# Will this change to a Trainium2 kernel pass its check?

The kernel runs 4 model parts in a row (aimv2, gmlpb, mamba370, rnnt) on the 8 cores of one Trainium2 chip. It is written with Tile and Bass and kept as a source tree under src/, which a build step joins into one file. The check builds it, runs it in the instruction-level simulator with the race detector on, and compares the outputs with a reference. The source before the change passes.

## The change

~~~diff
--- a/src/aimv2/attention.py
+++ b/src/aimv2/attention.py
@@ -9,7 +9,7 @@
 from src.common.lanes import Steps
 from src.common.pe import warm
 from src.common.section import behind, finished, section
-from src.gmlpb.position import pad, permute
+from src.gmlpb.position import Turn, pad, permute
 WEIGHTS = {1: "k", 2: "q", 5: "v"}
 FRONT = ("SQ0", "SQ1", "RT0", "SC0", "RT1", "T0", "SC1", "T1", "D0", "SQ2", "Wk", "D1", "RT2", "SC2", "k0a", "SQ3", "T2", "Wq", "RT3", "Ek0a",
          "D2", "q0a", "SC3", "SQ5", "T3", "Eq0a", "SQ4", "D3", "RT4", "SQ6", "SC4", "k0b", "SC5", "Ek0b", "T4", "SQ7", "q0b", "SQ8", "D4",
@@ -73,12 +73,18 @@
         padded = pad(k, nc.gpsimd, k.pool, "recv2")
         k.pool.hold(nc.gpsimd)
         permute(k, range(4, 8))
+        permuted = k.pool.n
         s.need(nc.gpsimd, "SC9")
         own = own_rows(k, own_lane, pid)
         run(BACK)
-        warm(k, k.bank[0], 12)
+        turn = Turn(k)
+        k.pool.hold(nc.tensor, permuted)
+        turn.tiles(k.bank[0:4], 4)
+        warm(k, k.bank[4], 12)
+        turned = [turn.copy(*at) for at in ((nc.vector, k.dve), (nc.scalar, k.act)) * 2]
         s.need(nc.gpsimd, "V9", "q2")
         permute(k, range(4))
+        finished(k, "wposT", *turned[2:])
         finished(k, "send1a", s.at["PD1"])
         finished(k, "send1b", s.at["PD2"])
         finished(k, "recv2", (k.pool, padded))
--- a/src/aimv2/dense.py
+++ b/src/aimv2/dense.py
@@ -23,7 +23,7 @@
         k.stream.issue("wpg")
         ready = [own.last_turn(k.bank[6])]
         own.root()
-        turn.tiles(k.bank[4:6])
+        turn.tiles(k.bank[4:6], 0)
         for lane, c in ready:
             lane.hold(nc.tensor, c)
         gate_up.ahead(k, 0, (k.bank[0], k.bank[1]))
@@ -47,17 +47,14 @@
         nc.scalar.preload_act_table_set(LN_EXP)
         k.act(nc.scalar.activation(k["hf"][:], k["hdt"][:, 1, :], ACT.Exp))
         copied[0].hold(nc.tensor, copied[1])
-        k.dve.hold(nc.tensor, ready)
+        k.dve.hold(nc.tensor, ready[-2])
         halves = [(k.bank[b], slice(256 * i, 256 * i + 256)) for i, b in enumerate((0, 4))]
-        counts = [first_sums(k, 0, bank, cols=cols) for bank, cols in halves]
-        turn.tiles([k.bank[b] for b in (5, 7, 3, 6)])
+        counts = [first_sums(k, 0, bank, cols=cols, late=(gate_up.GROUPS[-1][0], ready[-1])) for bank, cols in halves]
         sums = gate_up.later(k, 0, (k.bank[1], k.bank[2]))
         ready = dense_in.norm_in(k, [lambda i=i, h=h: first_out(k, 0, *h, counts[i]) for i, h in enumerate(halves)], k.bank[4])
         k.stream.issue("down11")
         nc.scalar.preload_act_table_set(GELU)
         left = gate_up.later_out(k, 0, (k.bank[1], k.bank[2]), sums)
-        for engine, lane in ((nc.scalar, k.act), (nc.scalar, k.act), (nc.vector, k.dve), (nc.vector, k.dve)):
-            copied = turn.copy(engine, lane)
         k.io[0].hold(nc.tensor, rows)
         k.io[0].hold(nc.vector, rows)
         done = dense_in.second_half(k, ready, [k.bank[b] for b in (0, 4, 1)], left)
@@ -68,11 +65,10 @@
         finished(k, "gvn", (k.dve, send))
         nc.scalar.preload_act_table_set(GELU)
         banks = [k.bank[b] for b in (3, 6, 7, 5)]
-        copied[0].hold(nc.tensor, copied[1])
         k.act.hold(nc.tensor, done[0])
         counts = dense_in.first_half(k, banks)
         k.act.hold(nc.tensor, done[2])
-        turn.tiles(k.bank[0:2])
+        turn.tiles(k.bank[0:2], 2)
         sums = gate_up.later(k, 1, (k.bank[2], k.bank[4]))
         order_positions(k)
         dense_in.gelu_first(k, counts, banks)
--- a/src/aimv2/down.py
+++ b/src/aimv2/down.py
@@ -1,9 +1,11 @@
 from src.common.dims import ABC, ALU, D
 from src.common.section import finished
 TILES = 22
-def first_sums(k, n, bank, lo=0, hi=TILES, cols=slice(0, 512)):
+def first_sums(k, n, bank, lo=0, hi=TILES, cols=slice(0, 512), late=(TILES, 0)):
     nc = k.nc
     for f in range(lo, hi):
+        if f == late[0]:
+            k.dve.hold(nc.tensor, late[1])
         k.stream.ready(nc.tensor, f"down{n}{f // 8}")
         last = nc.tensor.matmul(bank[0:ABC, cols], k["hid"][:, f, 0:ABC], k[f"down{n}{f // 8}"][:, f % 8, cols], start=f == 0, stop=f == TILES - 1)
     return k.pe(last)
--- a/src/aimv2/gate_up.py
+++ b/src/aimv2/gate_up.py
@@ -66,5 +66,5 @@
         sg_read[g] = dve(nc.vector.tensor_tensor(hid[:, f0:f0 + cnt, 0:width], sg, view[1], ALU.mult))
         banks.give((act, c), (dve, sg_read[g]))
         behind(g)
-    return dve.n
+    return [sg_read[g] for g in range(len(GROUPS))]
 
--- a/src/gmlpb/dense_out.py
+++ b/src/gmlpb/dense_out.py
@@ -11,12 +11,13 @@
         gate = k["uT"][:].rearrange("p (c q) t -> p q c t", q=2)
         k.stream.ready(nc.tensor, "wout0", "wout1")
         for q in range(2):
-            if q:
-                dve.hold(nc.sync, c)
-                k.stream.issue("rin1")
-            c = dve(nc.vector.tensor_tensor(prod[:, 8 * q:8 * q + 8], k[f"recv3_{q}"][:], gate[:, q], ALU.mult))
-            dve.hold(nc.tensor, c)
             for core in range(8):
+                if core % 4 == 0:
+                    half = slice(core, core + 4)
+                    dve.hold(nc.tensor, dve(nc.vector.tensor_tensor(prod[:, 8 * q + core:8 * q + core + 4], k[f"recv3_{q}"][:, half], gate[:, q, half], ALU.mult)))
+                    if q == core == 0:
+                        dve.hold(nc.sync)
+                        k.stream.issue("rin1")
                 u = 2 * core + q
                 nc.tensor.matmul(k.bank[5][0:ABC, :], prod[:, 8 * q + core, :], k[f"wout{u // 8}"][:, u % 8, :], start=u == 0, stop=False)
         row = slice(96, 97)
--- a/src/gmlpb/position.py
+++ b/src/gmlpb/position.py
@@ -14,15 +14,14 @@
             k.stream.release(name, k.pool, c)
 class Turn:
     def __init__(self, k):
-        self.k, self.done, self.open = k, 0, []
-    def tiles(self, banks):
+        self.k, self.open = k, []
+    def tiles(self, banks, first):
         k = self.k
-        for bank in banks:
-            ps, t = bank[:].bitcast(BF16)[0:ABC, 0:768].rearrange("p (c t) -> p c t", c=8), self.done
+        for t, bank in enumerate(banks, first):
+            ps = bank[:].bitcast(BF16)[0:ABC, 0:768].rearrange("p (c t) -> p c t", c=8)
             for c in range(8):
                 last = k.nc.tensor.transpose(ps[:, c], k[f"wpp{t}"][:, c, :], k["ident"][0:ABC, 0:ABC])
             self.open.append((t, ps, k.pe(last)))
-            self.done += 1
     def copy(self, engine, lane):
         k = self.k
         t, ps, count = self.open.pop(0)
~~~

## Review

The change moves the Turn transposes and copies of four of the eight tiles from dense.py into attention.py. Which files does src/ hold?

~~~text
$ wc -l src/*
     1 src/NAME
    78 src/aimv2/attend.py
    87 src/aimv2/attention.py
     8 src/aimv2/config.py
    87 src/aimv2/dense.py
    32 src/aimv2/down.py
    69 src/aimv2/gate_up.py
    31 src/aimv2/loads.py
    44 src/aimv2/norm.py
    48 src/aimv2/plan.py
    61 src/aimv2/project.py
    43 src/aimv2/qkv.py
    40 src/aimv2/scores.py
   206 src/build.py
    19 src/common/arena.py
    42 src/common/consts.py
    10 src/common/dims.py
    22 src/common/exchange.py
    36 src/common/kit.py
    42 src/common/lanes.py
    15 src/common/norms.py
    40 src/common/outputs.py
    40 src/common/pe.py
    27 src/common/section.py
    44 src/common/stream.py
    43 src/common/vectors.py
     2 src/gmlpb/config.py
    74 src/gmlpb/dense_in.py
    47 src/gmlpb/dense_out.py
    33 src/gmlpb/loads.py
    25 src/gmlpb/plan.py
    31 src/gmlpb/position.py
    36 src/gmlpb/spatial.py
    26 src/main.py
     4 src/mamba370/config.py
    33 src/mamba370/link.py
    12 src/mamba370/loads.py
    52 src/mamba370/mix.py
    73 src/mamba370/own.py
    46 src/mamba370/plan.py
    48 src/mamba370/project.py
    97 src/mamba370/sequence.py
    55 src/mamba370/steps.py
    26 src/mamba370/weights.py
     1 src/rnnt/config.py
    19 src/rnnt/drive.py
    55 src/rnnt/last.py
    14 src/rnnt/loads.py
    70 src/rnnt/loop.py
   100 src/rnnt/mlp.py
    23 src/rnnt/plan.py
    40 src/schedule.py
  2257 total
~~~

The change calls Turn from attention.py, so the whole back part of that file matters. Which instructions stand around the new calls, and what does run do there?

~~~text
$ cat -n src/aimv2/attention.py | sed -n '1,80p'
1	from src.aimv2.attend import Attend
2	from src.aimv2.config import TILES
3	from src.aimv2.loads import gain, own_rows, qkv_weight, x_tile
4	from src.aimv2.norm import Norm
5	from src.aimv2.qkv import Heads
6	from src.aimv2.scores import Scores
7	from src.common import consts, vectors
8	from src.common.dims import LN_EXP
9	from src.common.lanes import Steps
10	from src.common.pe import warm
11	from src.common.section import behind, finished, section
12	from src.gmlpb.position import pad, permute
13	WEIGHTS = {1: "k", 2: "q", 5: "v"}
14	FRONT = ("SQ0", "SQ1", "RT0", "SC0", "RT1", "T0", "SC1", "T1", "D0", "SQ2", "Wk", "D1", "RT2", "SC2", "k0a", "SQ3", "T2", "Wq", "RT3", "Ek0a",
15	         "D2", "q0a", "SC3", "SQ5", "T3", "Eq0a", "SQ4", "D3", "RT4", "SQ6", "SC4", "k0b", "SC5", "Ek0b", "T4", "SQ7", "q0b", "SQ8", "D4",
16	         "T5", "Eq0b", "RT6", "M0_0", "SC6", "V0", "D5", "SC7", "T6", "M1_0", "R0_0", "D6", "SQ9", "V1", "T7", "RT8", "M2_0", "R1_0", "V2",
17	         "D7", "SC8", "M3_0", "R2_0", "SC9", "T8", "R3_0", "k1", "D8", "Ek1", "T9", "D9", "M0_1", "R0_1", "V3", "M1_1", "R1_1", "EV0", "V4",
18	         "M2_1", "R2_1", "V5", "M3_1", "R3_1", "k2", "Ek2", "V6", "M0_2", "R0_2", "M1_2", "R1_2", "V7", "M2_2", "R2_2", "M3_2", "R3_2",
19	         "EV1", "q1", "CL0", "CP0", "Eq1")
20	BACK = ("S0_0", "CN0", "S0_1", "B0_0", "B0_1", "M4_0", "X0_0", "R4_0", "V8", "X0_1", "M5_0", "R5_0", "V9", "S0_2", "EV2", "B0_2", "M6_0",
21	        "X0_2", "R6_0", "P0_0", "S0_3", "M7_0", "B0_3", "R7_0", "P0_1", "X0_3", "M4_1", "R4_1", "S0_4", "B0_4", "M5_1", "R5_1", "X0_4",
22	        "P0_2", "M6_1", "R6_1", "P0_3", "M7_1", "R7_1", "P0_4", "M4_2", "R4_2", "M5_2", "R5_2", "q2", "Eq2", "M6_2", "R6_2", "M7_2", "R7_2",
23	        "S1_0", "S1_1", "CL1", "M8_0", "CP1", "CN1", "NA0", "R8_0", "PL0", "B1_0", "PD0", "B1_1", "X1_0", "M9_0", "R9_0", "X1_1", "S1_2",
24	        "B1_2", "M8_1", "R8_1", "P1_0", "X1_2", "M9_1", "R9_1", "P1_1", "S1_3", "B1_3", "M8_2", "R8_2", "X1_3", "P1_2", "M9_2", "R9_2",
25	        "CL2", "S1_4", "B1_4", "P1_3", "CP2", "X1_4", "CN2", "S2_0", "P1_4", "B2_0", "X2_0", "NA1", "S2_1", "B2_1", "X2_1", "S2_2", "B2_2",
26	        "PL1", "X2_2", "PD1", "P2_0", "S2_3", "B2_3", "P2_1", "X2_3", "S2_4", "B2_4", "P2_2", "X2_4", "P2_3", "P2_4", "NA2", "PL2", "PD2")
27	def attention(k):
28	    nc = k.nc
29	    with section(k, "aimv2_attention"):
30	        s = Steps(k)
31	        norm, heads, scores = Norm(k, s), Heads(k, s), Scores(k, s, (6, 7))
32	        attend = Attend(k, s, scores)
33	        nc.scalar.preload_act_table_set(LN_EXP)
34	        ready = consts.first(k)
35	        ga, w, own_lane, vector_lane = k.io[TILES], dict(zip("kqv", k.io[TILES + 1:TILES + 4])), k.io[TILES + 4], k.io[TILES + 5]
36	        for i in range(TILES):
37	            x_tile(k, i)
38	            if i == 0:
39	                gain(k, ga)
40	            if i in WEIGHTS:
41	                qkv_weight(k, WEIGHTS[i], w[WEIGHTS[i]])
42	        k.stream.issue("up4")
43	        k.pool.hold(nc.tensor, ready)
44	        k.pool.hold(nc.scalar, ready)
45	        k.pool.hold(nc.vector, ready)
46	        warm(k, k.bank[7], 8)
47	        ga.hold(nc.gpsimd)
48	        s.mark("ga", k.pool, nc.gpsimd.tensor_copy(k["ga"][:], k["garows"][:]))
49	        heads.scale("v", w["v"], nc.gpsimd, k.pool)
50	        steps = {"SQ": norm.square, "RT": norm.root, "SC": norm.scale, "T": norm.turn, "D": norm.drain, "V": heads.values, "EV": heads.values_out,
51	                 "M": scores.rows, "R": scores.reduce, "CL": scores.close, "CP": scores.spread, "CN": scores.spread_out,
52	                 "S": attend.score, "B": attend.bias, "X": attend.weights, "P": attend.product, "NA": attend.normalize, "PL": attend.turn, "PD": attend.place}
53	        def run(names):
54	            for name in names:
55	                if name[0] == "W":
56	                    heads.scale(name[1], w[name[1]], nc.vector, k.dve)
57	                elif name[0] in "kq":
58	                    heads.project(name)
59	                elif name[0:2] in ("Ek", "Eq"):
60	                    heads.project_out(name[1:])
61	                else:
62	                    kind = name.rstrip("0123456789_")
63	                    steps[kind](*[int(n) for n in name[len(kind):].split("_")])
64	        pid = nc.gpsimd.partition_id()
65	        rows = vectors.load(k, vector_lane, pid)
66	        run(FRONT)
67	        s.need(nc.gpsimd, "SQ7")
68	        k.pool.hold(nc.gpsimd)
69	        k.pool(nc.gpsimd.memset(k["v"][:, :, 128:129], 1.0))
70	        k.pool.hold(nc.tensor)
71	        consts.rest(k)
72	        k.pool.hold(nc.gpsimd)
73	        padded = pad(k, nc.gpsimd, k.pool, "recv2")
74	        k.pool.hold(nc.gpsimd)
75	        permute(k, range(4, 8))
76	        s.need(nc.gpsimd, "SC9")
77	        own = own_rows(k, own_lane, pid)
78	        run(BACK)
79	        warm(k, k.bank[0], 12)
80	        s.need(nc.gpsimd, "V9", "q2")
~~~

The change edits Turn in position.py to take the first tile number. What do pad, permute and Turn.copy read and write, and which tiles do they name?

~~~text
$ cat -n src/gmlpb/position.py | sed -n '1,80p'
1	from src.common.dims import A, AB, ABC, BF16
2	def pad(k, engine, lane, name):
3	    return lane(engine.memset(k[name][ABC:128], 0.0))
4	def permute(k, tiles):
5	    g = k.nc.gpsimd
6	    for t in tiles:
7	        name = f"wp{t // 4}"
8	        k.stream.ready(g, name)
9	        src, out = k[name][:, t % 4, :], k[f"wpp{t}"]
10	        g.tensor_copy(out[:, :, 0:A].rearrange("p c (i j) -> p c i j", i=10), src[:, 0:480].rearrange("p (i c j) -> p c i j", i=10, c=8))
11	        g.tensor_copy(out[:, :, A:AB], src[:, 480:512].rearrange("p (c r) -> p c r", c=8))
12	        c = k.pool(g.tensor_copy(out[:, :, AB:ABC], src[:, 512:768].rearrange("p (c r) -> p c r", c=8)))
13	        if t % 4 == 3:
14	            k.stream.release(name, k.pool, c)
15	class Turn:
16	    def __init__(self, k):
17	        self.k, self.done, self.open = k, 0, []
18	    def tiles(self, banks):
19	        k = self.k
20	        for bank in banks:
21	            ps, t = bank[:].bitcast(BF16)[0:ABC, 0:768].rearrange("p (c t) -> p c t", c=8), self.done
22	            for c in range(8):
23	                last = k.nc.tensor.transpose(ps[:, c], k[f"wpp{t}"][:, c, :], k["ident"][0:ABC, 0:ABC])
24	            self.open.append((t, ps, k.pe(last)))
25	            self.done += 1
26	    def copy(self, engine, lane):
27	        k = self.k
28	        t, ps, count = self.open.pop(0)
29	        k.pe.hold(engine, count)
30	        copy = engine.copy if engine is k.nc.scalar else engine.tensor_copy
31	        return lane, lane(copy(k["wposT"][0:ABC, :, ABC * t:ABC * t + ABC], ps))
~~~

The change removes one turn.tiles call and four copies from dense.py. In which order do the remaining calls run, and which Turn object do they use?

~~~text
$ cat -n src/aimv2/dense.py | sed -n '1,80p'
1	from src.aimv2 import gate_up
2	from src.aimv2.down import first_out, first_sums
3	from src.aimv2.project import Own
4	from src.common import vectors
5	from src.common.dims import ACT, GELU, LN_EXP, SILU
6	from src.common.section import finished, section
7	from src.gmlpb import dense_in
8	from src.gmlpb.loads import constants, order_positions
9	from src.gmlpb.position import Turn, pad
10	from src.mamba370 import weights
11	ISSUE = {1: "down01", 2: "win1", 4: "win2", 5: "win0"}
12	def dense(k):
13	    nc = k.nc
14	    with section(k, "aimv2_dense"):
15	        own, turn = Own(k), Turn(k)
16	        rows = constants(k, k.io[0])
17	        k.stream.issue("wzv")
18	        own.last_sums()
19	        own.sums(0)
20	        own.last_root()
21	        c = own.sums(1)
22	        k.pe.hold(nc.sync, c)
23	        k.stream.issue("wpg")
24	        ready = [own.last_turn(k.bank[6])]
25	        own.root()
26	        turn.tiles(k.bank[4:6])
27	        for lane, c in ready:
28	            lane.hold(nc.tensor, c)
29	        gate_up.ahead(k, 0, (k.bank[0], k.bank[1]))
30	        ready += own.turn((k.bank[7], k.bank[6]))
31	        gate_up.ahead(k, 1, (k.bank[2], k.bank[3]))
32	        k.stream.take(nc.vector)
33	        nc.scalar.preload_act_table_set(SILU)
34	        for _ in range(2):
35	            copied = turn.copy(nc.scalar, k.act)
36	        def behind(g):
37	            if g == 0:
38	                vectors.turn(k, k.bank[6:8])
39	                pad(k, nc.vector, k.dve, "wposT")
40	            if g in ISSUE:
41	                k.stream.issue(ISSUE[g])
42	            if g == 1:
43	                weights.halves(k)
44	            if 2 <= g <= 4:
45	                weights.fold(k, g - 2)
46	        ready = gate_up.gate_up(k, ready, behind)
47	        nc.scalar.preload_act_table_set(LN_EXP)
48	        k.act(nc.scalar.activation(k["hf"][:], k["hdt"][:, 1, :], ACT.Exp))
49	        copied[0].hold(nc.tensor, copied[1])
50	        k.dve.hold(nc.tensor, ready)
51	        halves = [(k.bank[b], slice(256 * i, 256 * i + 256)) for i, b in enumerate((0, 4))]
52	        counts = [first_sums(k, 0, bank, cols=cols) for bank, cols in halves]
53	        turn.tiles([k.bank[b] for b in (5, 7, 3, 6)])
54	        sums = gate_up.later(k, 0, (k.bank[1], k.bank[2]))
55	        ready = dense_in.norm_in(k, [lambda i=i, h=h: first_out(k, 0, *h, counts[i]) for i, h in enumerate(halves)], k.bank[4])
56	        k.stream.issue("down11")
57	        nc.scalar.preload_act_table_set(GELU)
58	        left = gate_up.later_out(k, 0, (k.bank[1], k.bank[2]), sums)
59	        for engine, lane in ((nc.scalar, k.act), (nc.scalar, k.act), (nc.vector, k.dve), (nc.vector, k.dve)):
60	            copied = turn.copy(engine, lane)
61	        k.io[0].hold(nc.tensor, rows)
62	        k.io[0].hold(nc.vector, rows)
63	        done = dense_in.second_half(k, ready, [k.bank[b] for b in (0, 4, 1)], left)
64	        nc.scalar.preload_act_table_set(LN_EXP)
65	        c = dense_in.norm_second(k, done)
66	        ready = dense_in.rstd_second(k, c)
67	        send = dense_in.scale_second(k, ready)
68	        finished(k, "gvn", (k.dve, send))
69	        nc.scalar.preload_act_table_set(GELU)
70	        banks = [k.bank[b] for b in (3, 6, 7, 5)]
71	        copied[0].hold(nc.tensor, copied[1])
72	        k.act.hold(nc.tensor, done[0])
73	        counts = dense_in.first_half(k, banks)
74	        k.act.hold(nc.tensor, done[2])
75	        turn.tiles(k.bank[0:2])
76	        sums = gate_up.later(k, 1, (k.bank[2], k.bank[4]))
77	        order_positions(k)
78	        dense_in.gelu_first(k, counts, banks)
79	        gelued = k.act.n
80	        for _ in range(2):
~~~

Turn.copy writes wposT, and the new code writes tiles 4 to 7 inside attention. Hazards: (a) wposT bytes shared with attention tensors, (b) banks 0 to 4 against attend and scores, (c) pool, act or dve counts, (d) late hold of hid, (e) lost bank holds in dense, (f) rin1 issued early. Where does the gmlpb plan place wposT and its neighbours?

~~~text
$ cat -n src/gmlpb/plan.py | sed -n '1,25p'
1	from src.common.arena import EXTRA, RECV
2	from src.common.arena import WORK as W
3	from src.common.dims import ABC, BF16, CORES, F32
4	from src.gmlpb.config import DIM, HALF, T
5	WPP = [W + 12352, W + 13888, W + 16640, W + 18176, *(EXTRA + 1536 * i for i in range(4))]
6	PLAN = {
7	    **{f"wpp{i}": (WPP[i], [ABC, CORES, ABC], BF16) for i in range(8)},
8	    "y1": (W + 15552, [ABC, DIM], BF16),
9	    "wposT": (W + 20480, [128, CORES, T], BF16),
10	    "gs": (W + 41728, [ABC, HALF], BF16),
11	    "bs": (W + 44800, [ABC, HALF], BF16),
12	    "brow": (W + 47872, [128, HALF], BF16),
13	    "gxn": (W + 50976, [ABC, DIM], BF16),
14	    "ghT": (W + 52000, [128, 4, ABC], BF16),
15	    "gstats": (W + 52768, [ABC, 32], F32),
16	    "gv": (W + 52896, [ABC, HALF], BF16),
17	    "send3_0": (W + 52896, [ABC, CORES, ABC], BF16),
18	    "send3_1": (W + 54432, [ABC, CORES, ABC], BF16),
19	    "prod": (W + 55968, [ABC, 16, ABC], BF16),
20	    "gvn": (W + 59040, [ABC, HALF], BF16),
21	    "uT": (W + 62112, [ABC, 16, ABC], BF16),
22	    "recv2": (RECV + 2560, [128, CORES, 192], BF16),
23	    "recv3_0": (RECV + 5632, [ABC, CORES, ABC], BF16),
24	    "recv3_1": (RECV + 7168, [ABC, CORES, ABC], BF16),
25	}
~~~

wposT may share bytes with attention tensors. Which tensors does the aimv2 plan place, and where?

~~~text
$ cat -n src/aimv2/plan.py | sed -n '1,48p'
1	from src.aimv2.config import DIM, T, TILES
2	from src.common.arena import CONST, EXTRA, RECV
3	from src.common.arena import WORK as W
4	from src.common.dims import ABC, BF16, D, F32, OWN
5	XN, PT = 4, 8
6	PLAN = {
7	    "hT": (W, [128, 8, T], BF16),
8	    "wqkv": (W + 20480, [128, 3, 8, 128], BF16),
9	    "qT": (W + 26624, [128, T], BF16),
10	    "kT": (W + 29184, [128, T], BF16),
11	    "v": (W + 31744, [128, 10, 132], BF16),
12	    "garows": (W + 34400, [128, 8], BF16),
13	    "ga": (W + 34400 + 256, [128, 8], F32),
14	    "stats1": (W + 34688, [128, 2, 16], F32),
15	    "junk": (W + 34816, [128, DIM], BF16),
16	    "squares": (W + 31744, [128, DIM], BF16),
17	    **{f"xn{i}": (W + 36864 + 2048 * i, [128, DIM], BF16) for i in range(XN)},
18	    **{f"xt{i}": (W + 45056 + 2048 * i, [128, DIM], BF16) for i in range(TILES)},
19	    **{f"pT{i}": (W + 38912 + 1024 * i, [128, 512], BF16) for i in range(PT)},
20	    "diag": (W + 47104, [128, 4, 128], BF16),
21	    "nmb0": (W + 48128, [128, 512], BF16),
22	    "nmb1": (W + 49152, [128, 512], BF16),
23	    "mixn": (W + 50176, [128, 4, 128], BF16),
24	    "send1a": (RECV + 14848, [128, 8, ABC], BF16),
25	    "send1b": (EXTRA + 6144, [128, 8, D], BF16),
26	    "mx": (CONST + 5216, [128, 10, 4], F32),
27	    "nm": (CONST + 5376, [128, 10], F32),
28	    "rinv": (CONST + 5440, [128, 12], F32),
29	    "recv1a": (RECV, [128, 8, ABC], BF16),
30	    "recv1b": (RECV + 1536, [128, 8, D], BF16),
31	    "x1_0": (W, [ABC, DIM], F32),
32	    "x1_1": (W + 4096, [128, 512], F32),
33	    "h2_0": (W + 6144, [ABC, DIM], BF16),
34	    "h2_1": (W + 8192, [128, 512], BF16),
35	    "h2T": (W + 9216, [128, 8, OWN], BF16),
36	    "y0_0": (W + 12352, [ABC, DIM], BF16),
37	    "y0_1": (W + 14400, [128, 512], BF16),
38	    "stats2": (W + 15424, [128, 16], F32),
39	    "hid": (W + 32768, [128, 22, OWN], BF16),
40	    "sg0": (W + 39808, [128, 3, OWN], BF16),
41	    "sg1": (W + 40768, [128, 3, OWN], BF16),
42	    "dth": (W + 15488, [128, 5, D], BF16),
43	    "dpart": (W + 55968, [128, 5, D], F32),
44	    "xo_0": (W + 59136, [ABC, DIM], BF16),
45	    "xo_1": (W + 61184, [128, 512], BF16),
46	    "gm_0": (W + 62208, [ABC, DIM], BF16),
47	    "gm_1": (W + 64256, [128, 512], BF16),
48	}
~~~

The gmlpb plan places wposT at W + 20480, where the aimv2 plan has wqkv, qT, kT and perhaps v of attention. The earlier lines did not show what finished and behind do, and the change calls finished for wposT with two entries, one dve and one act. Does section.py check or wait on anything with them?

~~~text
$ cat -n src/common/section.py | sed -n '1,27p'
1	from contextlib import contextmanager
2	@contextmanager
3	def section(k, name):
4	    for lane in k.lanes:
5	        lane.restart()
6	    k.stream.restart()
7	    k.used, k.early, done = {}, {}, {}
8	    with k.tc.tile_critical(name=name, done=done):
9	        yield
10	        ends = [(lane, lane.n) for lane in k.lanes if lane.n and lane not in k.loose]
11	        for tensor_name, tensor in k.used.items():
12	            for lane, count in k.early.get(tensor_name, ends):
13	                done.setdefault((lane.sem, count), []).append(tensor[:])
14	        for lane in k.lanes:
15	            if lane.n:
16	                done.setdefault((lane.sem, lane.n), [])
17	    k.used = None
18	def finished(k, names, *at):
19	    for n in [names] if isinstance(names, str) else names:
20	        k.early[n] = at
21	def behind(k):
22	    t = k["scrap"]
23	    k.dve(k.nc.vector.memset(t[0:1, 0:1], 0.0))
24	    k.act(k.nc.scalar.copy(t[32:33, 0:1], k["eps"][32:33, :]))
25	    if k.pool.n:
26	        k.pool.hold(k.nc.gpsimd)
27	        k.pool(k.nc.gpsimd.memset(t[64:65, 0:1], 0.0))
~~~

The earlier lines show attend.product, normalize, turn and place as the last steps of BACK. Which banks do they use, and which lanes last read them?

~~~text
$ cat -n src/aimv2/attend.py | sed -n '1,78p'
1	from src.aimv2.config import BLOCKS, CLASSES, SCALE
2	from src.aimv2.plan import PT
3	from src.aimv2.qkv import chunk
4	from src.common.dims import A, ACT, ALU, BF16, CORES, STEPS
5	PAIRS = ((0, 1), (2, 3))
6	SUMS = (4, 5)
7	class Attend:
8	    def __init__(self, k, s, scores):
9	        self.k, self.s, self.scores, self.pairs, self.slot = k, s, scores, 0, {}
10	    def score(self, b, g):
11	        k, s, nc, (c0, n) = self.k, self.s, self.k.nc, BLOCKS[b]
12	        s.need(nc.tensor, *sorted({chunk("q", t) for t in range(c0 // 128, (c0 + n) // 128)}), chunk("k", 2 * g))
13	        pair = self.slot[b, g] = PAIRS[self.pairs % 2]
14	        self.pairs += 1
15	        for i, bank in enumerate(pair):
16	            r = 2 * g + i
17	            s.take(nc.tensor, bank, f"X{b}_{g}")
18	            last = nc.tensor.matmul(k.bank[bank][:, 0:n], k["kT"][:, 128 * r:128 * r + 128], k["qT"][:, c0:c0 + n], start=True, stop=False)
19	        s.mark(f"S{b}_{g}", k.pe, last)
20	    def bias(self, b, g):
21	        k, s, nc, n = self.k, self.s, self.k.nc, BLOCKS[b][1]
22	        s.need(nc.tensor, f"CN{b}")
23	        for i, bank in enumerate(self.slot[b, g]):
24	            row = slice(32 * i, 32 * i + 1)
25	            last = nc.tensor.matmul(k.bank[bank][:, 0:n], k["ones"][row, :], k[f"nmb{b % 2}"][row, 0:n], start=False, stop=True)
26	        s.mark(f"B{b}_{g}", k.pe, last)
27	    def weights(self, b, g):
28	        k, s, nc, n = self.k, self.s, self.k.nc, BLOCKS[b][1]
29	        s.need(nc.scalar, f"B{b}_{g}")
30	        for i, bank in enumerate(self.slot[b, g]):
31	            slot = (2 * g + i + 2 * b) % PT
32	            s.take(nc.scalar, f"pT{slot}", f"P{b}_{g}")
33	            last = nc.scalar.activation(k[f"pT{slot}"][:, 0:n], k.bank[bank][:, 0:n], ACT.Exp, scale=SCALE)
34	        s.mark(f"X{b}_{g}", k.act, last)
35	    def product(self, b, g):
36	        k, s, nc, nt = self.k, self.s, self.k.nc, BLOCKS[b][1] // 128
37	        s.need(nc.tensor, f"X{b}_{g}", f"EV{g // 2}")
38	        if g == 0:
39	            for bank in SUMS:
40	                s.take(nc.tensor, bank, f"NA{b}")
41	        for i in range(2):
42	            r = 2 * g + i
43	            for t in range(nt):
44	                out = k.bank[SUMS[t // 2]][:, 256 * (t % 2):256 * (t % 2) + 129]
45	                last = nc.tensor.matmul(out, k[f"pT{(r + 2 * b) % PT}"][:, 128 * t:128 * t + 128], k["v"][:, r, 0:129], start=r == 0 and t % 2 == 0,
46	                                        stop=r == 9 and t % 2 == 1, skip_group_check=True)
47	        s.mark(f"P{b}_{g}", k.pe, last)
48	    def normalize(self, b):
49	        k, s, nc, nt = self.k, self.s, self.k.nc, BLOCKS[b][1] // 128
50	        s.need(nc.vector, f"P{b}_4")
51	        for h in range(nt // 2):
52	            k.dve(nc.vector.reciprocal(k["rinv"][:, 4 * b + 2 * h:4 * b + 2 * h + 2], k.bank[SUMS[h]][:].rearrange("p (t f) -> p t f", t=2)[:, :, 128]))
53	        k.dve.hold(nc.vector)
54	        s.take(nc.vector, "mixn", f"PL{b}")
55	        for t in range(nt):
56	            src = k.bank[SUMS[t // 2]][:, 256 * (t % 2):256 * (t % 2) + 128]
57	            last = nc.vector.tensor_scalar(k["mixn"][:, t, :], src, k["rinv"][:, 4 * b + t:4 * b + t + 1], None, ALU.mult)
58	        s.mark(f"NA{b}", k.dve, last)
59	    def turn(self, b):
60	        k, s, nc, nt = self.k, self.s, self.k.nc, BLOCKS[b][1] // 128
61	        s.need(nc.tensor, f"NA{b}")
62	        ps = self.scores.take(f"PL{b}", f"PD{b}")[:].bitcast(BF16)
63	        for t in range(nt):
64	            last = nc.tensor.transpose(ps[:, 128 * t:128 * t + 128], k["mixn"][:, t, :], k["ident"][:])
65	        s.mark(f"PL{b}", k.pe, last)
66	    def place(self, b):
67	        k, s, nc = self.k, self.s, self.k.nc
68	        s.need(nc.vector, f"PL{b}")
69	        ps = k.bank[self.scores.bank[f"PL{b}"]][:].bitcast(BF16)
70	        for blk, lo, cols, name, core, cores, off, w in CLASSES:
71	            if blk == b:
72	                out, cells = k[name][:, core:core + cores, off:off + w], ps[:, lo:lo + cols]
73	                if w == A:
74	                    out, cells = out.rearrange("p c (i j) -> p c i j", i=STEPS), cells.rearrange("p (i c j) -> p c i j", i=STEPS, c=CORES)
75	                else:
76	                    cells = cells.rearrange("p (c l) -> p c l", l=w)
77	                last = nc.vector.tensor_copy(out, cells)
78	        s.mark(f"PD{b}", k.dve, last)
~~~

Banks 0 to 3 serve score and weights. The attend lines name scores.take for banks 6 and 7. What do the rows, reduce, close and spread steps use, and on which engine do they read qT and kT?

~~~text
$ cat -n src/aimv2/scores.py | sed -n '1,40p'
1	from src.aimv2.config import BLOCKS
2	from src.aimv2.qkv import chunk
3	from src.common.dims import ALU, AX
4	class Scores:
5	    def __init__(self, k, s, banks):
6	        self.k, self.s, self.banks, self.turn, self.bank = k, s, banks, 0, {}
7	    def take(self, name, reader):
8	        b = self.bank[name] = self.banks[self.turn % 2]
9	        self.turn += 1
10	        self.s.take(self.k.nc.tensor, b, reader)
11	        return self.k.bank[b]
12	    def rows(self, t, j):
13	        k, s, nc, (c0, n) = self.k, self.s, self.k.nc, BLOCKS[j]
14	        s.need(nc.tensor, chunk("q", t), *sorted({chunk("k", r) for r in range(c0 // 128, (c0 + n) // 128)}))
15	        bank = self.take(f"M{t}_{j}", f"R{t}_{j}")
16	        s.mark(f"M{t}_{j}", k.pe, nc.tensor.matmul(bank[:, 0:n], k["qT"][:, 128 * t:128 * t + 128], k["kT"][:, c0:c0 + n], start=True, stop=True))
17	    def reduce(self, t, j):
18	        k, s, n = self.k, self.s, BLOCKS[j][1]
19	        s.need(k.nc.vector, f"M{t}_{j}")
20	        s.mark(f"R{t}_{j}", k.dve, k.nc.vector.tensor_reduce(k["mx"][:, t, j:j + 1], k.bank[self.bank[f"M{t}_{j}"]][:, 0:n], AX.X, ALU.max))
21	    def close(self, b):
22	        k, s, nc, (c0, n) = self.k, self.s, self.k.nc, BLOCKS[b]
23	        t0, cnt = c0 // 128, n // 128
24	        s.need(nc.vector, *[f"R{t}_{j}" for t in range(t0, t0 + cnt) for j in range(3)])
25	        k.dve(nc.vector.tensor_reduce(k["nm"][:, t0:t0 + cnt], k["mx"][:, t0:t0 + cnt, 0:3], AX.X, ALU.max, negate=True))
26	        k.dve.hold(nc.vector)
27	        s.take(nc.vector, "diag", f"CP{b}")
28	        for t in range(cnt):
29	            last = nc.vector.tensor_scalar(k["diag"][:, t, :], k["ident"][:], k["nm"][:, t0 + t:t0 + t + 1], None, ALU.mult)
30	        s.mark(f"CL{b}", k.dve, last)
31	    def spread(self, b):
32	        k, s, cnt = self.k, self.s, BLOCKS[b][1] // 128
33	        s.need(k.nc.tensor, f"CL{b}")
34	        bank = self.take(f"CP{b}", f"CN{b}")
35	        s.mark(f"CP{b}", k.pe, k.nc.tensor.matmul(bank[:, 0:128 * cnt], k["ones"][:], k["diag"][:, 0:cnt, :], start=True, stop=True))
36	    def spread_out(self, b):
37	        k, s, n = self.k, self.s, BLOCKS[b][1]
38	        s.need(k.nc.scalar, f"CP{b}")
39	        s.take(k.nc.scalar, f"nmb{b % 2}", f"B{b}_4")
40	        s.mark(f"CN{b}", k.act, k.nc.scalar.copy(k[f"nmb{b % 2}"][:, 0:n], k.bank[self.bank[f"CP{b}"]][:, 0:n]))
~~~

The hazard on bytes of wqkv, qT, kT and v is open. Which engines write and read them in the Heads steps?

~~~text
$ cat -n src/aimv2/qkv.py | sed -n '1,43p'
1	from src.aimv2.config import CHUNKS, VTILES
2	from src.common.dims import ALU
3	BANK = {"k0a": 2, "q0a": 3, "k0b": 2, "q0b": 3, "k1": 2, "k2": 3, "q1": 2, "q2": 6}
4	VBANK = (4, 5, 4)
5	class Heads:
6	    def __init__(self, k, s):
7	        self.k, self.s = k, s
8	    def scale(self, w, lane, engine, mine):
9	        k, s, t = self.k, self.s, self.k["wqkv"][:, "qkv".index(w)]
10	        lane.hold(engine)
11	        s.need(engine, "ga")
12	        if engine is k.nc.vector:
13	            last = engine.tensor_tensor(t, t, k["ga"][:].unsqueeze(2).to_broadcast([128, 8, 128]), ALU.mult)
14	        else:
15	            for kt in range(8):
16	                last = engine.tensor_scalar(t[:, kt], t[:, kt], k["ga"][:, kt:kt + 1], None, ALU.mult)
17	        s.mark("W" + w, mine, last)
18	    def project(self, name):
19	        k, s, nc, (c0, n) = self.k, self.s, self.k.nc, CHUNKS[name[1:]]
20	        s.need(nc.tensor, "W" + name[0], *[f"D{i}" for i in range(c0 // 128, (c0 + n) // 128)])
21	        s.take(nc.tensor, BANK[name], "E" + name)
22	        for kt in range(8):
23	            last = nc.tensor.matmul(k.bank[BANK[name]][:, 0:n], k["wqkv"][:, "qkv".index(name[0]), kt, :], k["hT"][:, kt, c0:c0 + n], start=kt == 0, stop=kt == 7)
24	        s.mark(name, k.pe, last)
25	    def project_out(self, name):
26	        k, s, nc, (c0, n) = self.k, self.s, self.k.nc, CHUNKS[name[1:]]
27	        s.need(nc.scalar, name)
28	        s.mark("E" + name, k.act, nc.scalar.copy(k[name[0] + "T"][:, c0:c0 + n], k.bank[BANK[name]][:, 0:n]))
29	    def values(self, i):
30	        k, s, nc, g = self.k, self.s, self.k.nc, i // 4
31	        bank, at = k.bank[VBANK[g]], 128 * (i % 4)
32	        s.need(nc.tensor, "Wv", f"D{i}")
33	        if i % 4 == 0:
34	            s.take(nc.tensor, VBANK[g], f"EV{g}")
35	        for kt in range(8):
36	            last = nc.tensor.matmul(bank[:, at:at + 128], k["hT"][:, kt, 128 * i:128 * i + 128], k["wqkv"][:, 2, kt, :], start=kt == 0, stop=kt == 7)
37	        s.mark(f"V{i}", k.pe, last)
38	    def values_out(self, g):
39	        k, s, nc, (r0, cnt) = self.k, self.s, self.k.nc, VTILES[g]
40	        s.need(nc.scalar, f"V{r0 + cnt - 1}")
41	        s.mark(f"EV{g}", k.act, nc.scalar.copy(k["v"][:, r0:r0 + cnt, 0:128], k.bank[VBANK[g]][:, 0:128 * cnt].rearrange("p (r e) -> p r e", e=128)))
42	def chunk(w, tile):
43	    return f"E{w}{next(c for c, (c0, n) in CHUNKS.items() if c0 <= 128 * tile < c0 + n)}"
~~~

Within attention, PE reads of qT, kT, wqkv and v precede the transposes whose counts the copies wait for, and P2_4 waits X2_4 for banks 0 and 1. The late argument holds PE inside first_sums on ready[-1], the hold before first_sums takes ready[-2], and both counts come from gate_up. What are GROUPS, the order of sg_read counts, and the bank ring there?

~~~text
$ cat -n src/aimv2/gate_up.py | sed -n '1,69p'
1	from src.common.dims import ABC, ACT, ALU, D, OWN
2	from src.common.lanes import Ring
3	AHEAD = [(0, 3), (3, 3)]
4	WHOLE = [(6, 2)]
5	PART = [(8, 5), (13, 5), (18, 4)]
6	GROUPS = AHEAD + WHOLE + PART
7	LATER = [(8, 4), (12, 5), (17, 5)]
8	FIRST, LAST, ALL = (0, ABC), (ABC, D), (0, OWN)
9	def _weight(k, which, f):
10	    if f < 20:
11	        name = f"{('gate', 'up')[which]}{f // 4}"
12	        return name, k[name][:, :, 128 * (f % 4):128 * (f % 4) + 128]
13	    return "gu5", k["gu5"][:, which, :, 128 * (f - 20):128 * (f - 20) + 128]
14	def _sums(k, pair, tiles, tokens, width, free=True):
15	    (f0, cnt), (t0, n) = tiles, tokens
16	    for f in range(f0, f0 + cnt):
17	        counts = []
18	        for which in range(2):
19	            name, w = _weight(k, which, f)
20	            k.stream.ready(k.nc.tensor, name)
21	            at = width * (f - f0) + (t0 if width == OWN else 0)
22	            for kt in range(8):
23	                last = k.nc.tensor.matmul(pair[which][:, at:at + n], w[:, kt, :], k["h2T"][:, kt, t0:t0 + n], start=kt == 0, stop=kt == 7)
24	            if f == f0 + cnt - 1 or f % 4 == 3:
25	                counts.append(k.pe(last))
26	        if free and (f % 4 == 3 or f == 21):
27	            for m in ("gate", "up") if f < 20 else ():
28	                k.stream.release(f"{m}{f // 4}", k.pe, k.pe.n)
29	            if f == 21:
30	                k.stream.release("gu5", k.pe, k.pe.n)
31	    return counts
32	def ahead(k, g, pair):
33	    _sums(k, pair, AHEAD[g], LAST, OWN, False)
34	def later(k, g, pair):
35	    return _sums(k, pair, LATER[g], LAST, D)
36	def later_out(k, g, pair, counts):
37	    nc, (f0, cnt) = k.nc, LATER[g]
38	    view = [p[:, 0:D * cnt].rearrange("p (i t) -> p i t", t=D) for p in pair]
39	    th, part = k["dth"][:, 0:cnt], k["dpart"][:, 0:cnt]
40	    k.pe.hold(nc.scalar, counts[0])
41	    k.dve.hold(nc.scalar)
42	    c = k.act(nc.scalar.activation(th, view[0], ACT.Tanh, scale=0.5))
43	    k.act.hold(nc.vector, c)
44	    k.dve(nc.vector.scalar_tensor_tensor(part, th, 1.0, view[0], ALU.add, ALU.mult))
45	    k.pe.hold(nc.vector, counts[1])
46	    k.dve.hold(nc.vector)
47	    return k.dve(nc.vector.scalar_tensor_tensor(k["hid"][:, f0:f0 + cnt, ABC:OWN], part, 0.5, view[1], ALU.mult, ALU.mult))
48	def gate_up(k, ready, behind):
49	    nc, act, dve, hid = k.nc, k.act, k.dve, k["hid"]
50	    banks = Ring([(k.bank[2 * i], k.bank[2 * i + 1]) for i in range(2)])
51	    for lane, c in ready:
52	        lane.hold(nc.tensor, c)
53	    sg_read = {}
54	    for g, (f0, cnt) in enumerate(GROUPS):
55	        pair = banks.take(nc.tensor)
56	        tokens, width = (FIRST, OWN) if g < 2 else (ALL, OWN) if g < 3 else (FIRST, ABC)
57	        read = _sums(k, pair, (f0, cnt), tokens, width, g < 3)
58	        sg = k[f"sg{g % 2}"][:].rearrange("p i t -> p (i t)")[:, 0:width * cnt].rearrange("p (i t) -> p i t", t=width)
59	        view = [p[:, 0:width * cnt].rearrange("p (i t) -> p i t", t=width) for p in pair]
60	        k.pe.hold(nc.scalar, read[0])
61	        if g >= 2:
62	            dve.hold(nc.scalar, sg_read[g - 2])
63	        c = act(nc.scalar.activation(sg, view[0], ACT.Silu))
64	        act.hold(nc.vector, c)
65	        k.pe.hold(nc.vector, read[1])
66	        sg_read[g] = dve(nc.vector.tensor_tensor(hid[:, f0:f0 + cnt, 0:width], sg, view[1], ALU.mult))
67	        banks.give((act, c), (dve, sg_read[g]))
68	        behind(g)
69	    return dve.n
~~~

By the gate_up lines, ready[-2] is a weaker hold for PE before first_sums. Line 80 of dense.py stands at the loop over the last two copies. What do the remaining lines declare as finished for wposT and its banks?

~~~text
$ cat -n src/aimv2/dense.py | sed -n '78,87p'
78	        dense_in.gelu_first(k, counts, banks)
79	        gelued = k.act.n
80	        for _ in range(2):
81	            turned = turn.copy(nc.vector, k.dve)
82	        last = k.pe.n
83	        end = gate_up.later_out(k, 1, (k.bank[2], k.bank[4]), sums)
84	        finished(k, "wposT", turned)
85	        finished(k, ["bank0", "bank1"], turned, (k.pe, last))
86	        finished(k, "bank2", (k.dve, end), (k.pe, last))
87	        finished(k, "bank3", (k.act, gelued), (k.pe, last))
~~~

rin1's earlier occupant is unseen, so that stays open. Does the changed kernel pass the check?

## Verdict

1. The change copies wposT tiles 4 to 7 inside attention, splits the dve wait of first_sums, and splits prod.
2. wposT (W+20480) covers wqkv, qT, kT and part of v and of squares. Formerly dense wrote it. Now Turn.copy waits for a PE count that follows the PE reads (qkv.py 23 and 36, scores.py 16, attend.py 18 and 45); their writers were awaited by PE.
3. Banks 0 to 3: product waits for X2_3 and X2_4 (attend.py 37). Bank 4: turn waits for NA2 (line 61) before warm.
4. wpp4 to wpp7: PE holds the pool count permuted; permute does not wait for those transposes.
5. finished names the last dve and last act copy, covering four copies. In dense, PE holds the first copies and done[2] before the last transposes, so the final dve count is ordered after them.
6. hid: ready[-2] covers groups 0 to 4 and bank 0; f 18 waits for group 5 before reading it, and also before banks 1, 2 and 3 are reused.
7. Banks 3, 6, 7, 5 lose only waits for copies that are gone.
8. prod: each half is held before its four matmuls. rin1 goes out after a shorter wait; its slot history was not read, so it stays open, likely harmless.
9. The heaviest risk, the shared bytes in step 2, comes out ordered, with Tile's section waits likely carrying it into dense.

Forecast: passes.

## The check

~~~text
tile_stack_aimv2_gmlpb_mamba370_rnnt.py: 49 modules, 2104 lines
Relative error of output 0 in the simulator: 3.362e-03
Relative error of output 1 in the simulator: 5.368e-03
Relative error of output 2 in the simulator: 7.170e-03
Relative error of output 3 in the simulator: 8.425e-03
1 passed
~~~

## What the pass rests on

The changed kernel passed; rin1's slot history stays unread. The order that the early transposes most directly need is the PE wait on the pool count permuted in attention.py. Does the race detector report the reads of wpp4 to wpp7 when that wait is taken away?

The line k.pool.hold(nc.tensor, permuted) makes PE wait until gpsimd has copied wp1 into wpp4 to wpp7. The earlier bare pool hold for PE stands before permute(k, range(4, 8)), so it covers none of these copies. Without the line, the transposes into banks 0 to 3 read wpp4 to wpp7 with nothing that orders them after the gpsimd writes. The race detector should object rather than the comparison.

~~~diff
--- a/src/aimv2/attention.py
+++ b/src/aimv2/attention.py
@@ -78,7 +78,6 @@
         own = own_rows(k, own_lane, pid)
         run(BACK)
         turn = Turn(k)
-        k.pool.hold(nc.tensor, permuted)
         turn.tiles(k.bank[0:4], 4)
         warm(k, k.bank[4], 12)
         turned = [turn.copy(*at) for at in ((nc.vector, k.dve), (nc.scalar, k.act)) * 2]
~~~

Data race: the simulator should stop with a RaceCondition between a gpsimd tensor_copy writing one of wpp4 to wpp7 and a PE transpose reading it in the attention section; likely no build refusal and no deadlock.

~~~text
tile_stack_aimv2_gmlpb_mamba370_rnnt.py: 49 modules, 2103 lines
E   concourse.bass_interp.WorkerRaceCondition: Worker process crashed during simulation: 1 (exit code 1), 2 (exit code 1), 3 (exit code 1), 4 (exit code 1), 5 (exit code 1), 6 (exit code 1), 7 (exit code 1), 8 (exit code 1)
E   Worker 1 raised bass_rust.RaceCondition: Single-core race (core 0)
E   READ(timed_kernel/wpp4_697) without proper synchronization with prior op WRITE(timed_kernel/wpp4_697) which is Pool instruction #57, but this READ is only synchronized with Pool instructions through #40.
E   Prior Instruction I-698 :  PL TensorCopy wait:S[slot1]>=96 out=[dt.bfloat16@timed_kernel/wpp4_697_set:[[768, 96], [96, 8], [1, 60]]] in=[dt.bfloat16@timed_kernel/wp1_143_set:[[3072, 96], [6, 8], [48, 10], [1, 6]]]  layer=timed_kernel
E   Current Instruction I-1133 :  PE Matmult out=[dt.bfloat16@bank0_set:[[1024, 96], [1, 96]]] in=[dt.bfloat16@timed_kernel/ident_103_set:[[128, 96], [1, 96]], dt.bfloat16@timed_kernel/wpp4_697_set:[[768, 96], [1, 96]]] start_tensor_calc=True stop_tensor_calc=True is_transpose=True tile_size=(128, 128) tile_position=(0, 0)  layer=timed_kernel
E   Prior WRITE AP: PhysicalAccessPattern(ap=[[768, 96], [96, 8], [1, 60]], offset=0, dtype=dt.bfloat16, dynamic_ap_info=None, memref='timed_kernel/wpp4_697', memsetref='timed_kernel/wpp4_697_set', shape_register=None, bass_ap=None)
E   Current READ AP: PhysicalAccessPattern(ap=[[768, 96], [1, 96]], offset=0, dtype=dt.bfloat16, dynamic_ap_info=None, memref='timed_kernel/wpp4_697', memsetref='timed_kernel/wpp4_697_set', shape_register=None, bass_ap=None)
E   Shadow view of prior WRITE:255
E   Shadow view of current READ:599
E   Prior Instruction Traceback:
E     File "test_sim_stack_aimv2_gmlpb_mamba370_rnnt.py", line 1161, in test_tile_stack_aimv2_gmlpb_mamba370_rnnt
E       _rtest()
E     File "test_sim_stack_aimv2_gmlpb_mamba370_rnnt.py", line 867, in test_tile_stack_aimv2_gmlpb_mamba370_rnnt
E       _ret = tile_stack_aimv2_gmlpb_mamba370_rnnt_kernel(tc, ins, outs)
E     File "src/main.py:26, in tile_stack_aimv2_gmlpb_mamba370_rnnt_kernel
E       schedule__run(k)
E     File "src/schedule.py:25, in schedule__run
E       aimv2_attention__attention(k)
E     File "src/aimv2/attention.py:75, in aimv2_attention__attention
E       gmlpb_position__permute(k, range(4, 8))
E     File "src/gmlpb/position.py:10, in gmlpb_position__permute
E       g.tensor_copy(out[:, :, 0:common_dims__A].rearrange("p c (i j) -> p c i j", i=10), src[:, 0:480].rearrange("p (i c j) -> p c i j", i=10, c=8))
E   Current Instruction Traceback:
E     File "test_sim_stack_aimv2_gmlpb_mamba370_rnnt.py", line 1161, in test_tile_stack_aimv2_gmlpb_mamba370_rnnt
E       _rtest()
E     File "test_sim_stack_aimv2_gmlpb_mamba370_rnnt.py", line 867, in test_tile_stack_aimv2_gmlpb_mamba370_rnnt
E       _ret = tile_stack_aimv2_gmlpb_mamba370_rnnt_kernel(tc, ins, outs)
E     File "src/main.py:26, in tile_stack_aimv2_gmlpb_mamba370_rnnt_kernel
E       schedule__run(k)
E     File "src/schedule.py:25, in schedule__run
E       aimv2_attention__attention(k)
E     File "src/aimv2/attention.py:81, in aimv2_attention__attention
E       turn.tiles(k.bank[0:4], 4)
E     File "src/gmlpb/position.py:23, in tiles
E       last = k.nc.tensor.transpose(ps[:, c], k[f"wpp{t}"][:, c, :], k["ident"][0:common_dims__ABC, 0:common_dims__ABC])
E   caused by RuntimeError: in instruction I-1133: OpDebugInfo(OpDebugInfoData { op_name: None, tensorizer_id: None, filename: Some("tile_stack_aimv2_gmlpb_mamba370_rnnt.py"), lineno: Some(758), bass_funcname: Some("gmlpb_position__Turn.tiles"), kernel_name: Some("test_tile_stack_aimv2_gmlpb_mamba370_rnnt:timed_kernel"), 
E   (The other workers' errors are in this exception's `raised`, and on stderr.)
1 failed
~~~

## Why

In src/aimv2/attention.py the changed kernel holds PE on the pool count `permuted`, taken right after `permute(k, range(4, 8))`, before the early `turn.tiles` call transposes wpp4 to wpp7. The check passed with that line. Without it, worker 1 raised RaceCondition: the PE read of wpp4 was synchronized with Pool instructions through #40, while the gpsimd write was #57. The runs do not isolate the other orders: the PE count that `Turn.copy` awaits before it writes wposT, the split dve waits around `first_sums`, or the earlier issue of rin1. In these two runs, with the transposes of wpp4 to wpp7 in the attention section, a PE wait on a pool count taken after their copies held, and without it the read of wpp4 raced.

Read before the verdict: src/aimv2/attention.py:1-80, src/gmlpb/position.py:1-80, src/aimv2/dense.py:1-80, src/gmlpb/plan.py:1-25, src/aimv2/plan.py:1-48, src/common/section.py:1-27, src/aimv2/attend.py:1-78, src/aimv2/scores.py:1-40, src/aimv2/qkv.py:1-43, src/aimv2/gate_up.py:1-69, src/aimv2/dense.py:78-87.
